# Will this change to a Trainium2 kernel pass its check?

The kernel runs 4 model parts in a row (deberta, fastc, griffin, zamba) on the 8 cores of one Trainium2 chip. It is written with Tile and Bass and kept as a source tree under src/, which a build step joins into one file. The check builds it, runs it in the instruction-level simulator with the race detector on, and compares the outputs with a reference. The source before the change passes.

## The change

~~~diff
--- a/src/deberta/attention.py
+++ b/src/deberta/attention.py
@@ -1,11 +1,14 @@
 from src.common import heads
 from src.common.norm import begin_rows
+from src.deberta import qkv
 from src.deberta.config import H, HALVES, T
-def attend(k, n):
+def attend(k, n, ws):
     pair = lambda name: (k[name + "0"], k[name + "1"])
     bias = k["cols0"][:, 12:18]
     counts = [n]
     def between(h):
+        if h == 2:
+            counts.append(qkv.queries(k, counts[-1], 1, ws, 7))
         if h == 8:
             counts.append(heads.scale(k, counts[-1], 0, H, 0, k["mix"], T))
         if h == 10:
--- a/src/deberta/qkv.py
+++ b/src/deberta/qkv.py
@@ -48,7 +48,7 @@
         nc.vector.tensor_tensor(out=k[f"keys_own{half}"][:], in0=ps, in1=bias, op=ALU.add).then_inc(k.dve, 1)
         done[(k.dve, v + 2 + half)] = [k[f"keys_own{half}"][:]]
     return p + 3, a, v + 3, g
-def queries(k, n, half, ws):
+def queries(k, n, half, ws, bank):
     p, a, v, g = n
     nc, b8 = k.nc, k["stat"][:, 56:62]
     if half == 0:
@@ -56,7 +56,7 @@
         v += 1
         nc.vector.wait_ge(k.dve, v)
     half_ready(k, WQ, half)
-    ps = by_feature(k, ws.view(FIRST + WQ, C, D), half, 0, T, 4 + half)
+    ps = by_feature(k, ws.view(FIRST + WQ, C, D), half, 0, T, bank)
     bias = b8[:, 3 * half : 3 * half + 3].unsqueeze(2).to_broadcast([128, 3, T])
     nc.vector.wait_ge(k.pe, p + 1)
     for odd in range(2):
--- a/src/deberta/sections.py
+++ b/src/deberta/sections.py
@@ -23,9 +23,8 @@
         n = build_consts(k)
         n = qkv.turn_x(k, n)
         n = qkv.keys(k, n, ws, done)
-        n = qkv.queries(k, n, 0, ws)
+        n = qkv.queries(k, n, 0, ws, 4)
         n = qkv.values(k, n, ws, done)
-        n = qkv.queries(k, n, 1, ws)
         close(k, done, n, "ident twice rev ones ones32 half cols0 stat x16 xT qz vrows vrows2 w0 w1 w2 banks0 banks1 banks2 banks3")
     for half in range(2):
         gather(k, k[f"keys{half}"][:], k[f"keys_own{half}"][:], "R p m t -> S p R m t")
@@ -37,7 +36,7 @@
             load.load_bias(k, j)
         for i in range(3, 12):
             ws.load(i, loads[i], done)
-        n = attention.attend(k, (0, 0, 0, 0))
+        n = attention.attend(k, (0, 0, 0, 0), ws)
         n = ffn.project(k, n, ws)
         f_plan.load_behind_deberta(k, ws, done, n)
         load_rows(k, k["vrows2"], g_load.rows(k) + z_load.rows(k), k.got[3])
@@ -46,6 +45,6 @@
         n = ffn.normed(k, n)
         n = f_load.turn_small(k, n)
         n = ffn.ffn(k, n, ws)
-        close(k, done, n, plan.MAIN + " " + f_plan.PREPARED + " ident rev ones half cols0 stat banks0 banks1 banks2 banks3")
+        close(k, done, n, plan.MAIN + " xT " + f_plan.PREPARED + " ident rev ones half cols0 stat banks0 banks1 banks2 banks3")
     return signal(k, [k[name] for name in "pos0 pos1 pos2 pos3 row_bo row_bdown row_gm row_bm".split()])
 
--- a/src/fastc/plan.py
+++ b/src/fastc/plan.py
@@ -51,6 +51,7 @@
     return out
 def load_behind_deberta(k, ws, done, n):
     nc, parts = k.nc, loads(k.ins)
+    nc.sync.wait_ge(k.pe, 1)
     for i in range(3):
         ws.load(FIRST + i, parts[i], done)
     nc.sync.wait_ge(k.pe, n[0])
~~~

## Review

The diff moves the second half of qkv.queries from the first section into attention.attend, with bank 7 in place of bank 5. Starting from the hunks in src/deberta/qkv.py: which semaphores does queries wait on and raise, which bank does by_feature write, and what do half_ready and the odd loop read and write?

~~~text
$ cat -n src/deberta/qkv.py | sed -n '1,80p'
1	from concourse import mybir
2	from src.deberta.config import C, D, EDGE, FIRST, OWN, T, WK, WQ, WV
3	ALU = mybir.AluOpType
4	VECTORS = 54
5	def turn_x(k, n):
6	    p, a, v, g = n
7	    nc, ps = k.nc, k.bank16(7)[:, 0 : C * T]
8	    nc.tensor.wait_ge(k.pool, g)
9	    nc.tensor.wait_ge(k.got[0], 48)
10	    for c in range(C):
11	        mm = nc.tensor.transpose(ps[:, c * T : c * T + T], k["x16"][0:T, c * 128 : c * 128 + 128], k["ident"][0:T, 0:T])
12	    mm.then_inc(k.pe, 1)
13	    nc.vector.wait_ge(k.pe, p + 1)
14	    nc.vector.tensor_copy(out=k["xT"][:], in_=ps.rearrange("p (c t) -> p c t", t=T)).then_inc(k.dve, 1)
15	    return p + 1, a, v + 1, g
16	def turn_vectors(k, p):
17	    nc, cols = k.nc, k.bank16(6)[:, 0:VECTORS]
18	    nc.tensor.wait_ge(k.got[1], 96)
19	    nc.tensor.transpose(cols, k["vrows"][0:VECTORS, :], k["ident"][0:VECTORS, 0:VECTORS]).then_inc(k.pe, 1)
20	    nc.vector.wait_ge(k.pe, p + 1)
21	    nc.vector.tensor_copy(out=k["cols0"][:, 0:VECTORS], in_=cols).then_inc(k.dve, 1)
22	def by_feature(k, w, half, lo, n, bank):
23	    ps = k.bank(bank)[:, 0 : 3 * n].rearrange("p (m t) -> p m t", t=n)
24	    for m in range(3):
25	        for c in range(C):
26	            f = (3 * half + m) * 128
27	            mm = k.nc.tensor.matmul(ps[:, m, :], lhsT=w[:, c, f : f + 128], rhs=k["xT"][:, c, lo : lo + n], start=c == 0, stop=c == C - 1)
28	    mm.then_inc(k.pe, 1)
29	    return ps
30	def half_ready(k, load, half):
31	    k.nc.tensor.wait_ge(k.got[8 + 2 * load + half], 16)
32	def load(k, ws, load, half, src):
33	    f = slice(384 * half, 384 * half + 384)
34	    dst = ws.view(FIRST + load, C, D)[:, :, f]
35	    k.nc.sync.dma_start(out=dst, in_=src[:, f].rearrange("(c p) n -> p c n", p=128)).then_inc(k.got[8 + 2 * load + half], 16)
36	def keys(k, n, ws, done):
37	    p, a, v, g = n
38	    nc = k.nc
39	    nc.tensor.wait_ge(k.dve, v)
40	    for half in range(2):
41	        half_ready(k, WK, half)
42	        ps = by_feature(k, ws.view(FIRST + WK, C, D), half, EDGE, OWN, half)
43	        if half == 0:
44	            turn_vectors(k, p + 1)
45	            nc.vector.wait_ge(k.dve, v + 1)
46	        bias = k["cols0"][:, 3 * half : 3 * half + 3].unsqueeze(2).to_broadcast([128, 3, OWN])
47	        nc.vector.wait_ge(k.pe, p + 1 + 2 * half)
48	        nc.vector.tensor_tensor(out=k[f"keys_own{half}"][:], in0=ps, in1=bias, op=ALU.add).then_inc(k.dve, 1)
49	        done[(k.dve, v + 2 + half)] = [k[f"keys_own{half}"][:]]
50	    return p + 3, a, v + 3, g
51	def queries(k, n, half, ws):
52	    p, a, v, g = n
53	    nc, b8 = k.nc, k["stat"][:, 56:62]
54	    if half == 0:
55	        nc.vector.tensor_scalar(out=b8, in0=k["cols0"][:, 6:12], scalar1=0.125, scalar2=None, op0=ALU.mult).then_inc(k.dve, 1)
56	        v += 1
57	        nc.vector.wait_ge(k.dve, v)
58	    half_ready(k, WQ, half)
59	    ps = by_feature(k, ws.view(FIRST + WQ, C, D), half, 0, T, 4 + half)
60	    bias = b8[:, 3 * half : 3 * half + 3].unsqueeze(2).to_broadcast([128, 3, T])
61	    nc.vector.wait_ge(k.pe, p + 1)
62	    for odd in range(2):
63	        rows, first = slice(64 * odd, 64 * odd + 64), 6 * half + odd
64	        out = k["qz"][rows, first : first + 5 : 2, :]
65	        nc.vector.scalar_tensor_tensor(out=out, in0=ps[rows, :, ::-1], scalar=0.125, in1=bias[rows], op0=ALU.mult, op1=ALU.add).then_inc(k.dve, 1)
66	    return p + 1, a, v + 2, g
67	def values(k, n, ws, done):
68	    p, a, v, g = n
69	    nc, w = k.nc, ws.view(FIRST + WV, C, D)
70	    for half in range(2):
71	        f, ps = slice(384 * half, 384 * half + 384), k.bank(2 + half)[0:OWN, 0:384]
72	        half_ready(k, WV, half)
73	        for c in range(C):
74	            mm = nc.tensor.matmul(ps, lhsT=k["xT"][:, c, EDGE : EDGE + OWN], rhs=w[:, c, f], start=c == 0, stop=c == C - 1)
75	        mm.then_inc(k.pe, 1)
76	        nc.scalar.wait_ge(k.pe, p + 1 + half)
77	        nc.scalar.copy(out=k[f"values_own{half}"][0:OWN, :], in_=ps).then_inc(k.act, 1)
78	        done[(k.act, a + 1 + half)] = [k[f"values_own{half}"][:]]
79	    return p + 2, a + 2, v, g
~~~

queries(half 1) waits on k.got[8 + 2 * WQ + 1] for 16 on the tensor engine, reads xT, the WQ weight view and stat[:, 59:62], and writes qz; the bank is now the parameter. Following the third file of the diff, src/deberta/sections.py: where does each section begin and end, what are the tile lists at close, and is got[8...] loaded before the section boundary?

~~~text
$ cat -n src/deberta/sections.py | sed -n '1,52p'
1	from src.common.consts import build_consts
2	from src.common.exchange import gather, signal
3	from src.common.section import close, section
4	from src.common.vectors import load_rows
5	from src.deberta import attention, ffn, load, plan, qkv
6	from src.fastc import load as f_load
7	from src.fastc import plan as f_plan
8	from src.griffin import load as g_load
9	from src.zamba import load as z_load
10	def run(k, ws):
11	    nc, loads = k.nc, plan.loads(k.ins)
12	    with section(k, "d_keys") as done:
13	        w = [k.ins["deberta_w_" + name] for name in "kqv"]
14	        qkv.load(k, ws, 0, 0, w[0])
15	        k.pid_act, k.pid_sp = nc.scalar.partition_id(), nc.sync.partition_id()
16	        load.load_rows(k, done)
17	        nc.sync.wait_ge(k.got[0], 48)
18	        for i, half in ((0, 1), (1, 0), (2, 0), (2, 1), (1, 1)):
19	            qkv.load(k, ws, i, half, w[i])
20	        load.load_bias(k, 0)
21	        done[(k.got[4], 48)] = [k["pos0"][:]]
22	        f_load.load_small(k, done)
23	        n = build_consts(k)
24	        n = qkv.turn_x(k, n)
25	        n = qkv.keys(k, n, ws, done)
26	        n = qkv.queries(k, n, 0, ws)
27	        n = qkv.values(k, n, ws, done)
28	        n = qkv.queries(k, n, 1, ws)
29	        close(k, done, n, "ident twice rev ones ones32 half cols0 stat x16 xT qz vrows vrows2 w0 w1 w2 banks0 banks1 banks2 banks3")
30	    for half in range(2):
31	        gather(k, k[f"keys{half}"][:], k[f"keys_own{half}"][:], "R p m t -> S p R m t")
32	    for half in range(2):
33	        gather(k, k[f"values{half}"][:], k[f"values_own{half}"][0:96, :], "R (c i) f -> S (R i) c f", c=6)
34	    with section(k, "d_main") as done:
35	        nc.sync.wait_ge(k.scored, 1)
36	        for j in range(1, 4):
37	            load.load_bias(k, j)
38	        for i in range(3, 12):
39	            ws.load(i, loads[i], done)
40	        n = attention.attend(k, (0, 0, 0, 0))
41	        n = ffn.project(k, n, ws)
42	        f_plan.load_behind_deberta(k, ws, done, n)
43	        load_rows(k, k["vrows2"], g_load.rows(k) + z_load.rows(k), k.got[3])
44	        z_load.load_small(k, k.got[3])
45	        done[(k.got[3], 16 * 27)] = [k[name][:] for name in ("vrows2", "z_wdt", "z_heads")]
46	        n = ffn.normed(k, n)
47	        n = f_load.turn_small(k, n)
48	        n = ffn.ffn(k, n, ws)
49	        close(k, done, n, plan.MAIN + " " + f_plan.PREPARED + " ident rev ones half cols0 stat banks0 banks1 banks2 banks3")
50	    return signal(k, [k[name] for name in "pos0 pos1 pos2 pos3 row_bo row_bdown row_gm row_bm".split()])
~~~

The boundary lies at src/deberta/sections.py lines 29 to 34: the WQ halves load in d_keys (line 19) while the moved half_ready would run in d_main, where attend starts from counts (0, 0, 0, 0). Following the import in line 3: does src/common/section.py clear pe, dve and the got semaphores at the boundary, and what does close order?

~~~text
$ cat -n src/common/section.py | sed -n '1,80p'
1	from contextlib import contextmanager
2	@contextmanager
3	def section(k, name):
4	    done = {}
5	    with k.tc.tile_critical(name=name, done=done):
6	        yield done
7	def close(k, done, n, names):
8	    tensors = [k[name] for name in names.split()]
9	    for sem, count in zip((k.pe, k.act, k.dve, k.pool), n):
10	        if count:
11	            done.setdefault((sem, count), []).extend(t[:] for t in tensors)
~~~

section.py clears nothing itself; close only lists tiles under (semaphore, count) for k.tc.tile_critical, so whether the library clears semaphores is still open. Following the import of heads in the attention.py hunk: when does src/common/heads.py call between(h), which banks and qz slices does each step read or write, and which counts does it wait on?

~~~text
$ cat -n src/common/heads.py | sed -n '1,80p'
1	from concourse import mybir
2	ALU = mybir.AluOpType
3	ACT = mybir.ActivationFunctionType
4	E = 64
5	N = 96
6	B = 6
7	def attend(k, q, heads, keys, values, qz, p, pt, neg, pos, T, between):
8	    nc, st = k.nc, k["stat"]
9	    per = heads // 2
10	    psum = lambda h: k.ps[h % 2][0:T, :].rearrange("p (r x) -> p r x", x=128)[:, :, 0:N]
11	    turned = lambda h: k.bank16(4 + h % 2)[:, 0 : B * T].rearrange("p (c t) -> p c t", t=T)
12	    def score(h):
13	        m, mine = h // 2, keys[h // per]
14	        for half in range(2):
15	            r = slice(4 * half, 4 * half + 4)
16	            mm = nc.tensor.matmul(psum(h)[:, r, :], lhsT=qz[:, h, :], rhs=mine[:, r, m % (per // 2), :], start=True, stop=True)
17	        mm.then_inc(k.scored, 1)
18	    def maximum(h):
19	        top = st[0:T, h : h + 1]
20	        nc.vector.wait_ge(k.scored, q + h + 1)
21	        if pos is None:
22	            op = nc.vector.tensor_reduce(out=top, in_=psum(h), axis=mybir.AxisListType.XY, op=ALU.max, negate=True)
23	        else:
24	            by_core = lambda ap: ap.rearrange("p (r x) -> p r x", x=N)
25	            op = nc.vector.tensor_tensor_reduce(
26	                out=by_core(neg[h % 2][0:T, :]), in0=psum(h), in1=by_core(pos(h)), scale=-1.0, scalar=3e38, op0=ALU.add, op1=ALU.min, accum_out=top
27	            )
28	        op.then_inc(k.topped, 1)
29	    def exponential(h):
30	        blocks = lambda ap: ap.rearrange("p r (c i) -> p r c i", i=16)
31	        src = psum(h) if pos is None else neg[h % 2][0:T, :].rearrange("p (r x) -> p r x", x=N)
32	        out = p[h % 2][0:T, :].rearrange("p (c r i) -> p r c i", c=B, r=8)
33	        nc.scalar.wait_ge(k.topped, q + h + 1)
34	        nc.scalar.activation(
35	            out=out, in_=blocks(src), func=ACT.Exp, bias=st[0:T, h : h + 1], scale=1.0 if pos is None else -1.0, accum_out=st[0:T, 16 + h : 17 + h]
36	        ).then_inc(k.exped, 1)
37	    def turn(h):
38	        nc.tensor.wait_ge(k.exped, q + h + 1)
39	        for c in range(B):
40	            mm = nc.tensor.transpose(turned(h)[:, c, :], p[h % 2][0:T, c * 128 : c * 128 + 128], k["ident"][0:T, 0:T])
41	        mm.then_inc(k.turned, 1)
42	    def mix(h):
43	        out = k.bank(6 + h // per)[0:T, (h % per) * E : (h % per) * E + E]
44	        nc.tensor.wait_ge((k.copied0, k.copied1)[h % 2], q // 2 + h // 2 + 1)
45	        for c in range(B):
46	            mm = nc.tensor.matmul(out, lhsT=pt[h % 2][:, c, :], rhs=values[h // per][:, c, h % per * E : h % per * E + E], start=c == 0, stop=c == B - 1)
47	        mm.then_inc(k.mixed, 1)
48	    nc.scalar.preload_act_table(ACT.Exp)
49	    score(0)
50	    score(1)
51	    maximum(0)
52	    maximum(1)
53	    exponential(0)
54	    for h in range(heads):
55	        turn(h)
56	        if h + 2 < heads:
57	            score(h + 2)
58	        if h:
59	            mix(h - 1)
60	        if h % 2 == 0:
61	            nc.vector.wait_ge(k.turned, q + h + 1)
62	            nc.vector.tensor_copy(out=pt[0][:], in_=turned(h)).then_inc(k.copied0, 1)
63	        if h + 2 < heads:
64	            maximum(h + 2)
65	        if h + 1 < heads:
66	            exponential(h + 1)
67	        if h % 2:
68	            nc.scalar.wait_ge(k.turned, q + h + 1)
69	            nc.scalar.copy(out=pt[1][:], in_=turned(h)).then_inc(k.copied1, 1)
70	        between(h)
71	    mix(heads - 1)
72	def scale(k, n, q, heads, i, mix, T):
73	    p, a, v, g = n
74	    nc, st, per = k.nc, k["stat"], heads // 2
75	    by_head = lambda ap: ap.rearrange("p (h e) -> p h e", e=E)
76	    at = per * i
77	    nc.vector.wait_ge(k.exped, q + at + per)
78	    nc.vector.reciprocal(out=st[0:T, 40 + at : 40 + at + per], in_=st[0:T, 16 + at : 16 + at + per]).then_inc(k.dve, 1)
79	    nc.vector.wait_ge(k.mixed, q + at + per)
80	    nc.vector.wait_ge(k.dve, v + 1)
~~~

heads.py: between(2) runs after maximum(4) (lines 63-70); score(6) is issued at h = 4 (line 57) behind turn(4), which waits exped 5, reached from maximum(4). Of heads.attend's own steps, mix at h = 7 (line 43) is the first to write bank 7 if heads is 12. Open hazards: qz write against score(6), bank 7, got[11], WQ bytes, xT, stat. From the first hunk: which arguments, bank readers and further waits does src/deberta/attention.py add?

~~~text
$ cat -n src/deberta/attention.py | sed -n '1,45p'
1	from src.common import heads
2	from src.common.norm import begin_rows
3	from src.deberta.config import H, HALVES, T
4	def attend(k, n):
5	    pair = lambda name: (k[name + "0"], k[name + "1"])
6	    bias = k["cols0"][:, 12:18]
7	    counts = [n]
8	    def between(h):
9	        if h == 8:
10	            counts.append(heads.scale(k, counts[-1], 0, H, 0, k["mix"], T))
11	        if h == 10:
12	            counts.append(heads.turn_back(k, counts[-1], H, 0, k["mix"], k["mixT"], k["rev"], bias, T))
13	    def pos(h):
14	        if h in (3, 6, 9):
15	            k.nc.vector.wait_ge(k.got[4 + h // 3], 48)
16	        return k[f"pos{h // 3}"][0:T, h % 3, :]
17	    heads.attend(k, 0, H, pair("keys"), pair("values"), k["qz"], pair("p"), pair("pt"), pair("s"), pos, T, between)
18	    for i, (lo, w) in enumerate(HALVES):
19	        begin_rows(k, k.bank(i)[0:T, 0:w], k["x16"][0:T, lo : lo + w], k["row_bo"][:, lo : lo + w], k["ident"])
20	    n = heads.scale(k, counts[-1], 0, H, 1, k["mix"], T)
21	    return heads.turn_back(k, n, H, 1, k["mix"], k["mixT"], k["rev"], bias, T)
~~~

The one wait written in attention.py itself is that of pos (line 15), on the vector engine; mix(6) at h = 7 waits copied0 4, issued by vector at h = 6 after queries, which closes bank 7 if H is 12. Next, from half_ready and ws.load in the diff: where are FIRST, WQ, H, got, pe and semaphore clears set, so that got[11] and the weight bytes can be settled?

~~~text
$ grep -rnE 'FIRST\b.*=|^[A-Z, ]+ = |k?\.got =|sem_clear|clear|alloc_semaphore|semaphore|def view|class .*:|tile_critical|w\{|"w[012]"|"xT"|"qz"' src
src/main.py:3:CORES = ("core_a", "core_b", "hbm")
src/main.py:6:VECTORS = ("griffin_b_y", "griffin_b_u", "griffin_rate", "griffin_b_r", "griffin_b_i", "griffin_b_o", "zamba_dt_bias", "zamba_a_log", "zamba_skip")
src/griffin/gates.py:5:ALU = mybir.AluOpType
src/griffin/gates.py:6:ACT = mybir.ActivationFunctionType
src/griffin/gates.py:7:SIZES = (A, B)
src/griffin/gates.py:22:    def view(x, tile):
src/griffin/handover.py:3:ALU = mybir.AluOpType
src/griffin/handover.py:4:ACT = mybir.ActivationFunctionType
src/griffin/handover.py:5:EDGE, T = 4, 104
src/griffin/config.py:1:N = 512
src/griffin/config.py:2:M = N // 2
src/griffin/config.py:3:D = 1024
src/griffin/config.py:4:A = 128
src/griffin/config.py:5:B = 32
src/griffin/config.py:6:CH = A + B
src/griffin/config.py:7:KC = 10
src/griffin/config.py:8:TAPS = 4
src/griffin/config.py:9:FF = 384
src/griffin/config.py:10:EPS = 1e-6
src/griffin/config.py:11:FIRST = 24
src/griffin/config.py:12:WUY, WRI, GU, UD = 0, 1, 2, 3
src/griffin/config.py:13:PART = 96
src/griffin/config.py:14:COLS = dict(g_a=0, g_m=8, b_y=16, b_u=17, rate=18, b_r=19, b_i=20, b_o=21, b_yb=22, b_ub=23, rateb=24, b_rb=25, b_ib=26, taps=27, tapsb=31)
src/griffin/inproj.py:4:ALU = mybir.AluOpType
src/griffin/inproj.py:5:ACT = mybir.ActivationFunctionType
src/griffin/inproj.py:6:PIECES = (((0, 2, 0, PART), (2, 1, 0, 64)), ((2, 1, 64, PART), (3, 2, 0, PART), (5, 1, 0, 32)))
src/griffin/inproj.py:7:BANKS = ((0, 1, 4, 5, 2), (3, 6, 7, 4, 5))
src/griffin/sections.py:26:    sums = lambda t: [send(k, k[f"g_x2{t}"][:], k[f"g_x2b{t}"][:], "R p t -> S p R t"), send(k, k[f"g_ss8{t}"][:], k[f"g_ssrow{t}"][:], "R p t -> S (R p) t")]
src/griffin/mlp.py:4:ALU = mybir.AluOpType
src/griffin/mlp.py:5:ACT = mybir.ActivationFunctionType
src/griffin/plan.py:17:HALVES = [t for i in range(2) for t in ((f"g_uca{i}", (128, M), BF), (f"g_ucb{i}", (128, M), BF), (f"g_gsa{i}", (128, M), BF), (f"g_gsb{i}", (128, M), BF))]
src/griffin/plan.py:18:HALVES += [t for i in range(2) for t in ((f"g_x2b{i}", (128, M), BF), (f"g_ssrow{i}", (1, M), F32))]
src/griffin/plan.py:48:    return ws.slots[(FIRST + load) % len(ws.slots)][:, at : at + blocks * width].rearrange("p (c n) -> p c n", n=width)
src/griffin/outproj.py:5:ALU = mybir.AluOpType
src/griffin/outproj.py:6:ACT = mybir.ActivationFunctionType
src/griffin/outproj.py:7:BANKS = ((6, 7), (0, 1))
src/griffin/outproj.py:27:    nc.scalar.copy(out=k[f"g_ssrow{t}"][:], in_=row).then_inc(k.act, 1)
src/griffin/outproj.py:29:    done[(k.act, a + 2)] = [k[f"g_ssrow{t}"][:]]
src/griffin/load.py:5:ALU = mybir.AluOpType
src/griffin/load.py:6:ACT = mybir.ActivationFunctionType
(156 lines in all)
~~~

The result was cut at 40 of 156 lines and showed griffin's constants and ws.slots indexing (src/griffin/plan.py line 48), not the deberta values nor any semaphore clear. Narrower, from ws.slots and k.got: where are slots, got semaphores and deberta's FIRST, WQ, H and T defined, and are xT and qz placed by address or by pool?

~~~text
$ grep -rnE 'slots|deberta.*FIRST|deberta/config.py|WQ|, H\b.*=|^H = |^T\b.*=|^FIRST|got = |got\b.*(alloc|range)|_clear|reset|\("xT"|\("qz"|"w[0-9]+"|"stat"' src
src/griffin/handover.py:8:    nc, st, y1 = k.nc, k["stat"], k["y1"][0:T, :]
src/griffin/config.py:11:FIRST = 24
src/griffin/plan.py:48:    return ws.slots[(FIRST + load) % len(ws.slots)][:, at : at + blocks * width].rearrange("p (c n) -> p c n", n=width)
src/deberta/config.py:2:H = 12
src/deberta/config.py:6:T = OWN + 2 * EDGE
src/deberta/config.py:10:FIRST = 0
src/deberta/config.py:11:WK, WQ, WV, WO, UP, DOWN = 0, 1, 2, 3, 4, 8
src/deberta/plan.py:6:    k.place_all(LAST, [("stat", (128, 64), F32), ("y0", (128, D), BF), ("vrows", (128, 128), BF), ("vrows1", (128, 128), BF), ("vrows2", (128, 128), BF)])
src/deberta/plan.py:12:    ("xT", (128, C, T), BF),
src/deberta/plan.py:15:    ("qz", (128, H, T), BF),
src/deberta/ffn.py:4:from src.deberta.config import C, D, DOWN, EPS, FF, FIRST, HALVES, T, UP, WO
src/deberta/qkv.py:2:from src.deberta.config import C, D, EDGE, FIRST, OWN, T, WK, WQ, WV
src/deberta/qkv.py:53:    nc, b8 = k.nc, k["stat"][:, 56:62]
src/deberta/qkv.py:58:    half_ready(k, WQ, half)
src/deberta/qkv.py:59:    ps = by_feature(k, ws.view(FIRST + WQ, C, D), half, 0, T, 4 + half)
src/common/norm.py:20:        k.nc.vector.bn_stats(out=k["stat"][0 : x.shape[0], 6 * i : 6 * i + 6], in_=x).then_inc(k.dve, 1)
src/common/norm.py:24:    nc, s = k.nc, k["stat"]
src/common/norm.py:34:    nc, s, half = k.nc, k["stat"], width // 256
src/common/norm.py:69:    nc, s = k.nc, k["stat"]
src/common/arena.py:24:        self.got = [tc.alloc_semaphore(f"got{i}") for i in range(14)]
src/common/stream.py:6:        self.slots = [k.place(f"w{i}", (128, SLOT // 2), BF, RING + SLOT * i) for i in range(SLOTS)]
src/common/stream.py:8:        return self.slots[i % SLOTS][:, 0 : chunks * width].rearrange("p (c n) -> p c n", n=width)
src/common/stream.py:10:        nc, sem, slot, count = self.k.nc, self.sem[i % SLOTS], self.slots[i % SLOTS], before
src/common/heads.py:8:    nc, st = k.nc, k["stat"]
src/common/heads.py:74:    nc, st, per = k.nc, k["stat"], heads // 2
src/fastc/config.py:2:H = 8
src/fastc/config.py:6:T = OWN + 2 * EDGE
src/fastc/config.py:11:FIRST = 12
src/fastc/plan.py:35:FIRST_PART = "y0 fx fnorm fhT fhid fraw ft1 ft2 f_qz f_diag f_rows cols1 rope rot"
src/zamba/config.py:4:H = 4
src/zamba/config.py:10:FIRST = 28
src/zamba/ssd.py:23:        mm = nc.tensor.matmul(run[:, H : 2 * H], lhsT=tri[:, i, 128:256], rhs=s[:, 16 + H * i : 16 + H * i + H], start=i == 0, stop=i == 1)
~~~

H is 12 and FIRST is 0, so bank 7 is closed and score(6) reads qz head 6 of half 1; got0 to got13 come from tc.alloc_semaphore (arena.py line 24), slots from RING + SLOT * i in stream.py. From src/deberta/plan.py lines 12 and 15: where is xT placed, which tiles overlap it, and does MAIN list qz and xT with the others?

~~~text
$ cat -n src/deberta/plan.py | sed -n '1,60p'
1	from src.common.arena import BF, F32, GA, GB, LAST, WORK
2	from src.deberta.config import C, D, FF, H, OWN, T
3	def place(k):
4	    k.place_all(GA, [*[(f"keys{i}", (128, 8, C // 2, OWN), BF) for i in range(2)], *[(f"values{i}", (128, C, D // 2), BF) for i in range(2)]])
5	    k.place_all(GB, [(f"pos{j}", (128, 3, D), BF) for j in range(4)] + [(n, (1, D), BF) for n in ("row_bo", "row_bdown", "row_gm", "row_bm")])
6	    k.place_all(LAST, [("stat", (128, 64), F32), ("y0", (128, D), BF), ("vrows", (128, 128), BF), ("vrows1", (128, 128), BF), ("vrows2", (128, 128), BF)])
7	    end = k.place_all(WORK, OWN_TENSORS)
8	    assert end <= LAST, end - WORK
9	    return end
10	OWN_TENSORS = [
11	    ("x16", (128, D), BF),
12	    ("xT", (128, C, T), BF),
13	    *[(f"keys_own{i}", (128, C // 2, OWN), BF) for i in range(2)],
14	    *[(f"values_own{i}", (128, D // 2), BF) for i in range(2)],
15	    ("qz", (128, H, T), BF),
16	    ("s0", (128, D), F32),
17	    ("s1", (128, D), F32),
18	    ("p0", (128, D), BF),
19	    ("p1", (128, D), BF),
20	    ("pt0", (128, C, T), BF),
21	    ("pt1", (128, C, T), BF),
22	    ("mix", (128, D), BF),
23	    ("mixT", (128, C, T), BF),
24	    ("norm", (128, D), BF),
25	    ("x1T", (128, C, T), BF),
26	    ("wide_gm", (128, D), F32),
27	    ("wide_bm", (128, D), F32),
28	    ("hidT", (128, FF // 128, T), BF),
29	]
30	MAIN = "x16 qz s0 s1 p0 p1 pt0 pt1 mix mixT norm x1T wide_gm wide_bm row_gm row_bm row_bo row_bdown hidT keys0 keys1 values0 values1 pos0 pos1 pos2 pos3 y0"
31	def loads(ins):
32	    w = lambda n: ins["deberta_w_" + n]
33	    out = [[("", 0, D, w(n)[:, :])] for n in ("k", "q", "v", "o")]
34	    out += [[("", 0, D, w("up")[:, D * j : D * j + D])] for j in range(4)]
35	    out += [[("", 0, D, w("down")[D * j : D * j + D, :])] for j in range(4)]
36	    return out
37	def columns(ins):
38	    v = lambda n: ins["deberta_" + n]
39	    return {"b_k": (0, v("b_k")), "b_q": (6, v("b_q")), "b_v": (12, v("b_v")), "g_a": (18, v("g_a")), "b_a": (24, v("b_a")), "b_up": (30, v("b_up"))}
~~~

xT and qz are separate OWN_TENSORS from WORK in deberta/plan.py lines 7-15, and MAIN (line 30) holds qz but not xT; fastc tiles prepared in d_main may still lie on xT. From the fourth file of the diff, src/fastc/plan.py: where are PREPARED tiles placed relative to xT, and what does load_behind_deberta wait on before slots FIRST + 0 to FIRST + 2?

~~~text
$ cat -n src/fastc/plan.py | sed -n '1,64p'
1	from src.common.arena import BF, F32, GB, LAST, WORK
2	from src.fastc.config import BLOCKS, C, D, FF, FIRST, OWN, ROWS, T, TAPS
3	def place(k):
4	    k.place_all(LAST + 2560, [("rope", (128, 4, T), F32), ("rot", (128, 128), BF), ("fropein", (128, 2, 32), BF), ("frope4", (128, 2, 4, 32), BF)])
5	    k.place("f_rows", (128, 2, D), BF, LAST + 5248)
6	    k.place_all(GB, [*[(f"f_keys{i}", (128, 8, C // 2, OWN), BF) for i in range(2)], *[(f"f_values{i}", (128, BLOCKS, D // 2), BF) for i in range(2)], ("f_diag", (128, TAPS * C, 128), BF)])
7	    k.place("y1", (128, D), BF, LAST + 5248)
8	    end = k.place_all(WORK, OWN_TENSORS)
9	    assert end <= LAST, end - WORK
10	OWN_TENSORS = [
11	    ("fx", (128, D), BF),
12	    ("ftmp", (128, D), F32),
13	    ("fnorm", (128, D), BF),
14	    ("fhT", (128, C, T), BF),
15	    ("fhid", (128, FF // 128, T), BF),
16	    ("fraw", (128, 2, C, T), BF),
17	    ("ft1", (128, C, T), F32),
18	    ("ft2", (128, C, T), F32),
19	    ("f_qz", (128, 2 * C, T), BF),
20	    ("f_keys_own", (128, C, OWN), BF),
21	    ("f_values_own", (128, D), BF),
22	    ("fu", (128, C, T), BF),
23	    ("fu2", (128, C, T), BF),
24	    ("fsig", (128, C, T), F32),
25	    ("fmix", (128, D), BF),
26	    ("fmixT", (128, C, T), BF),
27	    ("wide_g", (128, D), F32),
28	    ("wide_b", (128, D), F32),
29	    ("f_p0", (128, 768), BF),
30	    ("f_p1", (128, 768), BF),
31	    ("f_pt0", (128, BLOCKS, T), BF),
32	    ("f_pt1", (128, BLOCKS, T), BF),
33	]
34	PREPARED = "vrows1 fropein frope4 cols1 rope rot"
35	FIRST_PART = "y0 fx fnorm fhT fhid fraw ft1 ft2 f_qz f_diag f_rows cols1 rope rot"
36	ATTENTION = "fx f_qz fmix fmixT wide_g wide_b f_p0 f_p1 f_pt0 f_pt1 f_keys0 f_keys1 f_values0 f_values1 f_rows cols1"
37	REST = "fx ftmp fnorm fhT fhid fu fu2 fsig wide_g wide_b y1 f_diag f_rows edge cols1"
38	def row(k, name):
39	    i = ROWS.index(name)
40	    at = 32 * (i % 3)
41	    return k["f_rows"][at : at + 1, i // 3, :]
42	def loads(ins):
43	    w = lambda n: ins["fastc_w_" + n]
44	    n = C * D
45	    out = [[("", 0, 1024, w("f1up")[:, 1024 * j : 1024 * j + 1024])] for j in range(2)]
46	    out += [[("", 0, D, w("f1down")[1024 * j : 1024 * j + 1024, :])] for j in range(2)]
47	    out += [[("", 0, D, w("q")[:, :]), ("", n, D, w("k")[:, :])], [("", 0, D, w("v")[:, :]), ("", n, D, w("o")[:, :])]]
48	    out += [[("", 0, 1024, w("pw1")[:, :])], [("", 0, D, w("pw2")[:, :])]]
49	    out += [[("", 0, 1024, w("f2up")[:, 1024 * j : 1024 * j + 1024])] for j in range(2)]
50	    out += [[("", 0, D, w("f2down")[1024 * j : 1024 * j + 1024, :])] for j in range(2)]
51	    return out
52	def load_behind_deberta(k, ws, done, n):
53	    nc, parts = k.nc, loads(k.ins)
54	    for i in range(3):
55	        ws.load(FIRST + i, parts[i], done)
56	    nc.sync.wait_ge(k.pe, n[0])
57	    ws.load(FIRST + 3, parts[3], done, 16)
58	    for j in range(2):
59	        nc.sync.wait_ge(k.upped, 6 * j + 6)
60	        ws.load(FIRST + 4 + j, parts[4 + j], done, 16)
61	def load_rest(k, ws, done):
62	    for i, part in enumerate(loads(k.ins)[6:]):
63	        ws.load(FIRST + 6 + i, part, done)
~~~

load_behind_deberta now waits pe 1 before the FIRST + 0..2 loads, with FIRST 12 in fastc, so the WQ matmuls likely precede that overwrite; the PREPARED tiles whose places are printed (vrows1, fropein, frope4, rope, rot) sit at LAST and above, not on xT; the place of cols1 is not printed. From k.tc.tile_critical in section.py and got[11]: does the library zero raw semaphores between critical sections, making half_ready in d_main wait for an increment that already happened?

~~~text
$ grep -rnE 'tile_critical|critical.*sem|sem.*critical|clear_sem|sem_clear|clear.*semaphore|reset.*semaphore' lib/concourse
(library or docs, not printed)
~~~

The grep pointed to lib/concourse/tile_rust.pyi line 849 for the definition of tile_critical; whether it clears semaphores was not shown yet. Reading from there: what does the stub say about semaphores used in the body at entry and exit, about done, and about how long the section's engines wait, which decides got[11] and the cross-section reads of stat, xT and w1?

~~~text
$ cat -n lib/concourse/tile_rust.pyi | sed -n '845,918p'
(library or docs, not printed)
~~~

The stub lists arguments alone and does not answer the clearing question. Hazards still open: got[11] in d_main, and qz head 6 written by vector after maximum(4) against score(6), besides WQ bytes, xT and stat. From tile_critical with done in section.py: do the docs say whether semaphores used in a body return to zero when the section is left, or when the next one begins?

~~~text
$ grep -rnE 'done=|tile_critical.*(sem|clear|zero|reset|count)|[Cc]ritical.*(clear|zero|reset)|(clear|zero|reset).*(critical|section|body)|semaphores?.*(cleared|to zero|to 0|reset)' docs
(library or docs, not printed)
~~~

The docs (02-tile.md line 147) showed that values under done count from the section's entry; whether got[11] is listed elsewhere was not shown, so it stays open and likely keeps its 16. The qz hazard is decided by heads.py lines 12-70. Does the check report a data race on qz between the vector write and score(6)?

## Verdict

1. The change moves queries(half 1), which writes qz heads 6 to 11 (qkv.py 62-65), from d_keys to between(2) in d_main, in bank 7.
2. Before, the section boundary (sections.py 29-34) stood between that write and the scores. Now only waits inside heads.attend can order them.
3. score(6) is issued at h = 4, right after turn(4) (heads.py 55-57), and reads qz[:, 6, :] (line 16). turn(4) waits exped 5, which exponential(4) raises after topped 5, which maximum(4) raises. maximum(4) is issued on vector at h = 2 (line 64), before between(2) (line 70). Of the other tensor waits ahead of score(6), that of mix(2) at h = 3 needs copied0 2, raised at line 62 of h = 2, also before between(2). Neither covers the qz write, and queries' own dve increments are awaited by no tensor line ahead of score(6). This should fire. score(7) at h = 5 is covered: exped 6 needs maximum(5), behind the write.
4. Bank 7: mix(6) at h = 7 waits copied0 4, a vector copy of h = 6, after queries. Closed.
5. WQ bytes: the added pe 1 wait precedes the FIRST + 0..2 loads; SLOTS was not read, so likely safe. xT is placed from WORK among deberta's OWN_TENSORS (deberta/plan.py 7-12), and PREPARED tiles with printed places lie from LAST up; the arena was not read.
6. got[11] in d_main remains open; it likely keeps 16. The qz race weighs most.

Forecast: data race.

## The check

~~~text
tile_stack_deberta_fastc_griffin_zamba.py: 46 modules, 1971 lines
E   concourse.bass_interp.WorkerRaceCondition: Worker process crashed during simulation: 1 (exit code 1), 2 (exit code 1), 3 (exit code 1), 5 (exit code 1), 6 (exit code 1), 7 (exit code 1)
E   Worker 1 raised bass_rust.RaceCondition: Single-core race (core 0)
E   READ(timed_kernel/qz_139) without proper synchronization with prior op WRITE(timed_kernel/qz_139) which is DVE instruction #27, but this READ is only synchronized with DVE instructions through #26.
E   Prior Instruction I-598 : DVE TensorScalarPtr wait:S[count_pe]>=8 out=[dt.bfloat16@timed_kernel/qz_139_set+624:[[1248, 64], [208, 3], [1, 104]]] in=[dt.float32@banks3_set+615:[[1024, 64], [104, 3], [-1, 104]], 0.125, dt.float32@timed_kernel/stat_128_set+59:[[64, 64], [1, 3], [0, 104]]] op0=AluOpType.mult reverse0=False op1=AluOpType.add reverse1=False apply_transpose=False is_tensor_scalar_addr=False is_scalar_tensor_tensor=True is_tensor_tensor_scan=False negate_second_output=False  update:S[count_dve]++1 layer=timed_kernel
E   Current Instruction I-629 :  PE Matmult wait:S[DMAHOSTGEN2_88]>=16 out=[dt.float32@banks0_set:[[1024, 104], [128, 4], [1, 96]]] in=[dt.bfloat16@timed_kernel/keys1_117_set:[[2304, 128], [288, 4], [1, 96]], dt.bfloat16@timed_kernel/qz_139_set+624:[[1248, 128], [1, 104]]] start_tensor_calc=True stop_tensor_calc=True tile_size=(128, 128) tile_position=(0, 0)  layer=timed_kernel
E   Prior WRITE AP: PhysicalAccessPattern(ap=[[1248, 64], [208, 3], [1, 104]], offset=624, dtype=dt.bfloat16, dynamic_ap_info=None, memref='timed_kernel/qz_139', memsetref='timed_kernel/qz_139_set', shape_register=None, bass_ap=None)
E   Current READ AP: PhysicalAccessPattern(ap=[[1248, 128], [1, 104]], offset=624, dtype=dt.bfloat16, dynamic_ap_info=None, memref='timed_kernel/qz_139', memsetref='timed_kernel/qz_139_set', shape_register=None, bass_ap=None)
E   Shadow view of prior WRITE:345
E   Shadow view of current READ:356
E   Prior Instruction Traceback:
E     File "test_sim_stack_deberta_fastc_griffin_zamba.py", line 1161, in test_tile_stack_deberta_fastc_griffin_zamba
E       _rtest()
E     File "test_sim_stack_deberta_fastc_griffin_zamba.py", line 867, in test_tile_stack_deberta_fastc_griffin_zamba
E       _ret = tile_stack_deberta_fastc_griffin_zamba_kernel(tc, ins, outs)
E     File "src/main.py:11, in tile_stack_deberta_fastc_griffin_zamba_kernel
E       schedule__run(tc, ins, outs, stack)
E     File "src/schedule.py:27, in schedule__run
E       fastc_sections__run(k, ws, deberta_sections__run(k, ws))
E     File "src/deberta/sections.py:39, in deberta_sections__run
E       n = deberta_attention__attend(k, (0, 0, 0, 0), ws)
E     File "src/deberta/attention.py:20, in deberta_attention__attend
E       common_heads__attend(k, 0, deberta_config__H, pair("keys"), pair("values"), k["qz"], pair("p"), pair("pt"), pair("s"), pos, deberta_config__T, between)
E     File "src/common/heads.py:70, in common_heads__attend
E       between(h)
E     File "src/deberta/attention.py:11, in between
E       counts.append(deberta_qkv__queries(k, counts[-1], 1, ws, 7))
E     File "src/deberta/qkv.py:65, in deberta_qkv__queries
E       nc.vector.scalar_tensor_tensor(out=out, in0=ps[rows, :, ::-1], scalar=0.125, in1=bias[rows], op0=deberta_qkv__ALU.mult, op1=deberta_qkv__ALU.add).then_inc(k.dve, 1)
E   Current Instruction Traceback:
E     File "test_sim_stack_deberta_fastc_griffin_zamba.py", line 1161, in test_tile_stack_deberta_fastc_griffin_zamba
E       _rtest()
E     File "test_sim_stack_deberta_fastc_griffin_zamba.py", line 867, in test_tile_stack_deberta_fastc_griffin_zamba
E       _ret = tile_stack_deberta_fastc_griffin_zamba_kernel(tc, ins, outs)
E     File "src/main.py:11, in tile_stack_deberta_fastc_griffin_zamba_kernel
E       schedule__run(tc, ins, outs, stack)
E     File "src/schedule.py:27, in schedule__run
E       fastc_sections__run(k, ws, deberta_sections__run(k, ws))
E     File "src/deberta/sections.py:39, in deberta_sections__run
E       n = deberta_attention__attend(k, (0, 0, 0, 0), ws)
E     File "src/deberta/attention.py:20, in deberta_attention__attend
...
E     File "src/common/heads.py:16, in score
E       mm = nc.tensor.matmul(psum(h)[:, r, :], lhsT=qz[:, h, :], rhs=mine[:, r, m % (per // 2), :], start=True, stop=True)
E   caused by RuntimeError: in instruction I-629: OpDebugInfo(OpDebugInfoData { op_name: None, tensorizer_id: None, filename: Some("tile_stack_deberta_fastc_griffin_zamba.py"), lineno: Some(323), bass_funcname: Some("common_heads__attend.<locals>.score"), kernel_name: Some("test_tile_stack_deberta_fastc_griffin_zamba:timed_kernel"), 
E   (The other workers' errors are in this exception's `raised`, and on stderr.)
1 failed
~~~

## Finding the cause

Yes, the check reports a race on qz: the vector write #27 at offset 624 (head 6 of 104 columns) against the PE matmul of score, synchronized through DVE #26. Moving the query step earlier keeps the same increments. From the counts in the diff: do lines under src/deberta wait on k.pe or k.dve with fixed numbers that the moved increments would upset?

~~~text
$ grep -rnE 'k\.pe\b|k\.dve\b|counts' src/deberta
src/deberta/attention.py:8:    counts = [n]
src/deberta/attention.py:11:            counts.append(qkv.queries(k, counts[-1], 1, ws, 7))
src/deberta/attention.py:13:            counts.append(heads.scale(k, counts[-1], 0, H, 0, k["mix"], T))
src/deberta/attention.py:15:            counts.append(heads.turn_back(k, counts[-1], H, 0, k["mix"], k["mixT"], k["rev"], bias, T))
src/deberta/attention.py:23:    n = heads.scale(k, counts[-1], 0, H, 1, k["mix"], T)
src/deberta/ffn.py:11:    k.nc.tensor.wait_ge(k.dve, v)
src/deberta/ffn.py:15:        mm.then_inc(k.pe, 1)
src/deberta/qkv.py:12:    mm.then_inc(k.pe, 1)
src/deberta/qkv.py:13:    nc.vector.wait_ge(k.pe, p + 1)
src/deberta/qkv.py:14:    nc.vector.tensor_copy(out=k["xT"][:], in_=ps.rearrange("p (c t) -> p c t", t=T)).then_inc(k.dve, 1)
src/deberta/qkv.py:19:    nc.tensor.transpose(cols, k["vrows"][0:VECTORS, :], k["ident"][0:VECTORS, 0:VECTORS]).then_inc(k.pe, 1)
src/deberta/qkv.py:20:    nc.vector.wait_ge(k.pe, p + 1)
src/deberta/qkv.py:21:    nc.vector.tensor_copy(out=k["cols0"][:, 0:VECTORS], in_=cols).then_inc(k.dve, 1)
src/deberta/qkv.py:28:    mm.then_inc(k.pe, 1)
src/deberta/qkv.py:39:    nc.tensor.wait_ge(k.dve, v)
src/deberta/qkv.py:45:            nc.vector.wait_ge(k.dve, v + 1)
src/deberta/qkv.py:47:        nc.vector.wait_ge(k.pe, p + 1 + 2 * half)
src/deberta/qkv.py:48:        nc.vector.tensor_tensor(out=k[f"keys_own{half}"][:], in0=ps, in1=bias, op=ALU.add).then_inc(k.dve, 1)
src/deberta/qkv.py:49:        done[(k.dve, v + 2 + half)] = [k[f"keys_own{half}"][:]]
src/deberta/qkv.py:55:        nc.vector.tensor_scalar(out=b8, in0=k["cols0"][:, 6:12], scalar1=0.125, scalar2=None, op0=ALU.mult).then_inc(k.dve, 1)
src/deberta/qkv.py:57:        nc.vector.wait_ge(k.dve, v)
src/deberta/qkv.py:61:    nc.vector.wait_ge(k.pe, p + 1)
src/deberta/qkv.py:65:        nc.vector.scalar_tensor_tensor(out=out, in0=ps[rows, :, ::-1], scalar=0.125, in1=bias[rows], op0=ALU.mult, op1=ALU.add).then_inc(k.dve, 1)
src/deberta/qkv.py:75:        mm.then_inc(k.pe, 1)
src/deberta/qkv.py:76:        nc.scalar.wait_ge(k.pe, p + 1 + half)
~~~

The race message settled the order hazard; SLOTS and the stream semaphore stayed open before the run. From src/common/stream.py, printed by the earlier search for slots: does the semaphore of the ring differ from got[11]?

~~~text
$ cat -n src/common/stream.py | sed -n '1,30p'
1	from src.common.arena import BF, RING, SLOT, SLOTS
2	class Stream:
3	    def __init__(self, k):
4	        self.k = k
5	        self.sem = [k.tc.alloc_semaphore(f"weights{i}") for i in range(SLOTS)]
6	        self.slots = [k.place(f"w{i}", (128, SLOT // 2), BF, RING + SLOT * i) for i in range(SLOTS)]
7	    def view(self, i, chunks, width):
8	        return self.slots[i % SLOTS][:, 0 : chunks * width].rearrange("p (c n) -> p c n", n=width)
9	    def load(self, i, parts, done, before=0):
10	        nc, sem, slot, count = self.k.nc, self.sem[i % SLOTS], self.slots[i % SLOTS], before
11	        for kind, at, pitch, src in parts:
12	            if kind == "b":
13	                pieces = [(slot[:, at : at + src.shape[2]], src)]
14	            else:
15	                src = src.rearrange("c p n -> p c n") if kind == "a" else src.rearrange("(c p) n -> p c n", p=128)
16	                start = at // pitch * pitch
17	                dst = slot[:, start : start + src.shape[1] * pitch].rearrange("p (c n) -> p c n", n=pitch)
18	                pieces = [(dst[:, :, at - start : at - start + src.shape[2]], src)]
19	            for out, piece in pieces:
20	                nc.sync.dma_start(out=out, in_=piece).then_inc(sem, 16)
21	                count += 16
22	        done.pop((sem, before), None)
23	        done[(sem, count)] = [slot[:]]
24	        return count
~~~

The deberta lines use counts relative to the passed n, so a shift of the query step upsets no fixed number, and stream.py shows weights semaphores apart from got[11]. The patch issues the step one head earlier, ahead of maximum(4) on vector. Does the check then pass, with score(6) covered by exped 5?

The race detector names a read of qz at offset 624, head 6, by the matmul of score (heads.py line 16), unordered with vector write #27 from queries (qkv.py line 65); the read is synchronized through #26. At h = 2, heads.py issues maximum(4) (line 64) and then between(2) (line 70), so the qz write stands behind maximum(4) on vector. At h = 4 the tensor engine runs turn(4), which waits exped 5; exponential(4) raises that after topped 5, from maximum(4). score(6) follows at once. That chain ends ahead of the write, and mix(2) waits copied0 2, issued earlier still. The changed line "if h == 2" in attention.py set it off; before, the write lay in d_keys. At h = 1 the write precedes maximum(4).

~~~diff
--- a/src/deberta/attention.py
+++ b/src/deberta/attention.py
@@ -7,7 +7,7 @@
     bias = k["cols0"][:, 12:18]
     counts = [n]
     def between(h):
-        if h == 2:
+        if h == 1:
             counts.append(qkv.queries(k, counts[-1], 1, ws, 7))
         if h == 8:
             counts.append(heads.scale(k, counts[-1], 0, H, 0, k["mix"], T))
~~~

The check likely passes: with the query step in between(1), both qz writes precede maximum(4) on vector, so topped 5 and exped 5 order them ahead of score(6). Increments and counts stay the same, bank 7 is still written by mix(6) later, and the step stays in d_main.

~~~text
tile_stack_deberta_fastc_griffin_zamba.py: 46 modules, 1971 lines
Relative error of output 0 in the simulator: 3.781e-03
Relative error of output 1 in the simulator: 5.708e-03
Relative error of output 2 in the simulator: 8.386e-03
Relative error of output 3 in the simulator: 9.517e-03
1 passed
~~~

## Why

The change called queries for half 1 from between(2) in src/deberta/attention.py. In src/common/heads.py, between(2) (line 70) follows maximum(4) (line 64), so the half-1 vector writes of qz (src/deberta/qkv.py line 65) stood behind maximum(4). At h = 4, turn(4) waits exped 5, which exponential(4) raises after topped 5 from maximum(4); score(6) then reads qz head 6. That chain does not cover the write. The changed run raised RaceCondition: the PE read at offset 624 was synchronized through DVE #26, while the write was #27. With h == 2 changed to h == 1 and nothing else, the writes came ahead of maximum(4), and that run passed.

In these versions the check passed with the qz write for head 6 issued on vector ahead of maximum(4), and failed with it issued behind.

Read before the verdict: src/deberta/qkv.py:1-80, src/deberta/sections.py:1-52, src/common/section.py:1-80, src/common/heads.py:1-80, src/deberta/attention.py:1-45, src/deberta/plan.py:1-60, src/fastc/plan.py:1-64, lib/concourse/tile_rust.pyi:845-918.
